# Will this change to a Trainium2 kernel pass its check?

The kernel runs 3 model parts in a row (lintf, moonenc, read2) on the 8 cores of one Trainium2 chip. It is written with Tile and Bass and kept as a source tree under src/, which a build step joins into one file. The check builds it, runs it in the instruction-level simulator with the race detector on, and compares the outputs with a reference. The source before the change passes.

## The change

~~~diff
--- a/src/moonenc/attend.py
+++ b/src/moonenc/attend.py
@@ -95,6 +95,7 @@
             out_of_psum(K, l, i)
         if i:
             values(K, l, i - 1)
+        spin(1)
     values(K, l, C.TILES - 1)
     divided(K, l)
     K.act.preload_act_table(AF.Gelu_apprx_tanh)
--- a/src/read2/config.py
+++ b/src/read2/config.py
@@ -6,8 +6,8 @@
 _WINDOWS = (
     ((5, "act"), (6, "dve"), (5, "act"), (6, "dve")),
     ((5, "act"), (7, "act"), (6, "act")), ((5, "act"), (7, "dve"), (6, "dve"), (5, "act"), (7, "dve")), ((5, "act"), (7, "act"), (6, "act")),
-    ((5, "act"), (7, "act"), (6, "act"), (5, "dve"), (7, "dve"), (6, "dve")), ((6, "act"), (7, "dve")),
-    ((6, "act"), (7, "dve"), (6, "act"), (7, "dve"), (6, "act"), (7, "dve"), (6, "act")),
+    ((5, "act"), (7, "act"), (6, "act"), (4, "dve"), (5, "act"), (7, "dve"), (6, "act"), (4, "dve"), (5, "dve"), (7, "act")),
+    ((6, "act"), (7, "dve")), ((6, "act"), (7, "dve"), (6, "dve")),
 )
 FILL = sum(_WINDOWS, ())
 _ENDS = [sum(map(len, _WINDOWS[: n + 1])) for n in range(len(_WINDOWS))]
--- a/src/read2/program.py
+++ b/src/read2/program.py
@@ -7,15 +7,16 @@
     K.dve.wait_ge(K.mm.dvC, 18)
     mlp.enter(K)
     fill.window(K, WINDOWS[4])
-    spin(8)
+    spin(1)
     mlp.hidden(K)
+    spin(4)
     mlp.partial(K)
     fill.window(K, WINDOWS[5])
     mlp.residual(K)
     spin(2)
     mlp.total(K)
     fill.window(K, WINDOWS[6])
-    spin(4)
+    spin(2)
 def leave(K):
     readout.run(K)
     combine.mixer(K)
~~~

## Review

The diff shows the names spin, FILL, WINDOWS and fill.window in its changed and context lines. Where in src are these names defined, imported and used?

~~~text
$ grep -rnE 'def spin|spin\(|FILL|WINDOWS|fill\.|import.*fill' src
src/schedule.py:14:from src.read2 import fill
src/schedule.py:17:from src.read2.config import FILL
src/schedule.py:65:        fill.wait_all(K, K.pool, len(FILL))
src/common/warm.py:2:def spin(pe, ident, bank, count):
src/moonenc/mlp.py:20:    warm.spin(pe, K.c.ident, banks.bank(K.pairs, 6), 2)
src/moonenc/mlp.py:34:    warm.spin(pe, K.c.ident, banks.bank(K.pairs, 6), 2)
src/moonenc/attend.py:79:    def spin(count):
src/moonenc/attend.py:80:        warm.spin(K.pe, K.c.ident, banks.bank(K.pairs, 7), count)
src/moonenc/attend.py:85:    spin(3)
src/moonenc/program.py:6:from src.read2 import fill
src/moonenc/program.py:7:from src.read2.config import WINDOWS
src/moonenc/program.py:15:    def spin(bank, count):
src/moonenc/program.py:16:        warm.spin(K.pe, K.c.ident, banks.bank(K.pairs, bank), count)
src/moonenc/program.py:22:    fill.wait_all(K, K.pe, WINDOWS[0].stop)
src/moonenc/program.py:27:            late.window(K, LC.LATE_WINDOWS[0])
src/moonenc/program.py:28:            spin(4, 2)
src/moonenc/program.py:30:            fill.window(K, WINDOWS[1])
src/moonenc/program.py:31:            spin(4, 4)
src/moonenc/program.py:33:        spin(4, 2)
src/moonenc/program.py:37:            late.window(K, LC.LATE_WINDOWS[1])
src/moonenc/program.py:38:            spin(0, 6)
src/moonenc/program.py:40:            late.wait_all(K, K.pe, LC.LATE_WINDOWS[1].stop)
src/moonenc/program.py:42:            fill.window(K, WINDOWS[2])
src/moonenc/program.py:43:            spin(0, 6)
src/moonenc/program.py:44:            fill.wait_all(K, K.pe, WINDOWS[2].stop)
src/moonenc/program.py:47:            late.window(K, LC.LATE_WINDOWS[2])
src/moonenc/program.py:48:            spin(0, 3)
src/moonenc/program.py:49:            mlp.merge(K, l, lambda: (late.window(K, LC.LATE_WINDOWS[3]), spin(0, 6)))
src/moonenc/program.py:54:            spin(0, 3)
src/moonenc/program.py:55:            mlp.merge(K, l, lambda: (fill.window(K, WINDOWS[3]), spin(0, 5), K.pe.wait_ge(K.lm.y, 3)))
src/moonenc/program.py:56:            fill.wait_all(K, K.pe, WINDOWS[3].stop)
src/read2/config.py:6:_WINDOWS = (
src/read2/config.py:12:FILL = sum(_WINDOWS, ())
src/read2/config.py:13:_ENDS = [sum(map(len, _WINDOWS[: n + 1])) for n in range(len(_WINDOWS))]
src/read2/config.py:14:WINDOWS = [range(end - len(w), end) for w, end in zip(_WINDOWS, _ENDS)]
src/read2/fill.py:7:    gaps.wait_all(engine, K.rm.fd, K.rm.fa, C.FILL, units)
src/read2/fill.py:12:        gaps.wait_bank(pe, K.rm.fd, K.rm.fa, C.FILL, u)
src/read2/fill.py:15:        out = banks.half(K.pairs, C.FILL[u][0])
src/read2/fill.py:24:        if C.FILL[u][1] != engine:
src/read2/fill.py:27:        src = banks.half(K.pairs, C.FILL[u][0])
(70 lines in all)
~~~

Terms: the old windows 4, 5 and 6 have 6+2+7=15 units, the new 10+2+3=15, so the list length stays. The new window 4 adds bank 4 entries. Hazards: bank 4 sharing, act/dve counts, engine order, output tile slots. What does fill.py do per unit on each engine?

~~~text
$ cat -n src/read2/fill.py | sed -n '1,60p'
1	from src.common import banks, gaps, mm
2	from src.common.names import AF, P
3	from src.common.stream import RING
4	from src.read2 import config as C
5	from src.order import N
6	def wait_all(K, engine, units):
7	    gaps.wait_all(engine, K.rm.fd, K.rm.fa, C.FILL, units)
8	def turns(K, units):
9	    pe, R = K.pe, K.r
10	    for u in units:
11	        g, b = (u // 4, u % 4) if u < 24 else (u - 24, 4)
12	        gaps.wait_bank(pe, K.rm.fd, K.rm.fa, C.FILL, u)
13	        load = N[f"r.tab{g}"]
14	        pe.wait_ge(K.ring[load % RING], 16 * (load // RING + 1))
15	        out = banks.half(K.pairs, C.FILL[u][0])
16	        if b < 4:
17	            pairs = [(out[:, t * P : (t + 1) * P], R.tab[:, g * C.TILES + t, b * P : (b + 1) * P]) for t in range(C.TILES)]
18	        else:
19	            pairs = [(out[64 * (t // 4) : 64 * (t // 4) + 64, (t % 4) * P : (t % 4 + 1) * P], R.tab[:, g * C.TILES + t, 512:]) for t in range(C.TILES)]
20	        mm.turn(pe, K.c.ident, pairs).then_inc(K.rm.fp, 1)
21	def out(K, units, engine):
22	    R = K.r
23	    for u in units:
24	        if C.FILL[u][1] != engine:
25	            continue
26	        g, b = (u // 4, u % 4) if u < 24 else (u - 24, 4)
27	        src = banks.half(K.pairs, C.FILL[u][0])
28	        dst, src = (R.tabT[:, C.SLOT[g], b, :], src) if b < 4 else (R.tab4[:, g, :], src[:, :512])
29	        if engine == "dve":
30	            K.dve.wait_ge(K.rm.fp, u + 1)
31	            K.dve.tensor_copy(dst, src).then_inc(K.rm.fd, 1)
32	        else:
33	            K.act.wait_ge(K.rm.fp, u + 1)
34	            K.act.activation(dst, src, AF.Copy).then_inc(K.rm.fa, 1)
35	def window(K, units):
36	    turns(K, units)
37	    out(K, units, "act")
38	    out(K, units, "dve")
~~~

The diff of read2's program.py shows mlp.enter before window 4 and mlp.hidden, partial, residual and total after it. Which banks do the stages of src/read2/mlp.py up to partial read and write, on which engines, behind which waits?

~~~text
$ cat -n src/read2/mlp.py | sed -n '1,80p'
1	from src.common import banks, exchange, mm, norm
2	from src.common.names import AF, OP
3	from src.common.stream import RING
4	from src.read2 import config as C
5	from src.order import N
6	def wait_load(K, engine, name):
7	    n = N["r." + name]
8	    engine.wait_ge(K.ring[n % RING], 16 * (n // RING + 1))
9	def inverse_rms(K, first, second, dv0, po0, meanwhile=None):
10	    dve, pool, R, T = K.dve, K.pool, K.r, K.rm
11	    mean, var = R.mv[:, 0:1], R.mv[:, 1:2]
12	    norm.moments(dve, R.st[:, 0:1], first, first.shape[-1])
13	    norm.moments(dve, R.st[:, 1:2], second, second.shape[-1]).then_inc(T.dv, 1)
14	    dve.wait_ge(T.dv, dv0 + 1)
15	    dve.bn_aggr(R.mv[:], R.st[:]).then_inc(T.dv, 1)
16	    dve.wait_ge(T.dv, dv0 + 2)
17	    dve.scalar_tensor_tensor(R.ms[:], mean, mean, var, OP.mult, OP.add).then_inc(T.dv, 1)
18	    dve.wait_ge(T.dv, dv0 + 3)
19	    dve.tensor_scalar(R.ms[:], R.ms[:], C.EPS, None, OP.add).then_inc(T.dv, 1)
20	    pool.wait_ge(T.dv, dv0 + 4)
21	    norm.inverse(pool, R.rstd[:], R.ms[:], K.c.half[: C.OWN]).then_inc(T.po, 1)
22	    if meanwhile:
23	        meanwhile()
24	    dve.wait_ge(T.po, po0 + 1)
25	def enter(K):
26	    dve, pool, R, T = K.dve, K.pool, K.r, K.rm
27	    inverse_rms(K, R.y, R.y[:, : C.EXTRA], 0, 0)
28	    wait_load(K, dve, "g_m")
29	    dve.scalar_tensor_tensor(R.h1[:, : C.WIDE], R.y, R.rstd[:], R.gain[:, 0, : C.WIDE], OP.mult, OP.mult)
30	    dve.scalar_tensor_tensor(R.h1[:, C.WIDE :], R.y[:, : C.EXTRA], R.rstd[:], R.gain[:, 0, C.WIDE :], OP.mult, OP.mult).then_inc(T.dv, 1)
31	    pool.wait_ge(T.dv, 5)
32	    exchange.gather(pool, R.h1A[:], R.h1[:], T.land_h1, T.sent, "R r c -> S (R r) c")
33	def hidden(K):
34	    pe, act, dve, R, T = K.pe, K.act, K.dve, K.r, K.rm
35	    x = R.h1A[:].rearrange("p (c b) -> p b c", b=C.KB)
36	    pe.wait_ge(T.land_h1, 16)
37	    turned = [banks.half(K.pairs, n)[: C.KP, :384] for n in range(2)]
38	    for n in range(2):
39	        mm.turn(pe, K.c.ident, [(turned[n][:, b * 128 : (b + 1) * 128], x[:, 3 * n + b, :]) for b in range(3)]).then_inc(T.pe, 1)
40	    dve.wait_ge(T.pe, 1)
41	    dve.tensor_copy(R.hT[:, 0:3, :].rearrange("p b t -> p (b t)"), turned[0]).then_inc(T.dv, 1)
42	    act.wait_ge(T.pe, 2)
43	    act.activation(R.hT[:, 3:6, :].rearrange("p b t -> p (b t)"), turned[1], AF.Copy).then_inc(T.ac, 1)
44	    for n in ("gate", "up"):
45	        wait_load(K, pe, n)
46	    pe.wait_ge(T.dv, 6)
47	    pe.wait_ge(T.ac, 1)
48	    acc = banks.bank(K.pairs, 2)
49	    mm.chain(pe, acc[:, : 2 * C.HID], [(R.hT[:, b, :], R.gu[:, b, :]) for b in range(C.KB)]).then_inc(T.pe, 1)
50	    act.wait_ge(T.pe, 3)
51	    act.activation(R.th[:], acc[:, : C.HID], AF.Tanh, scale=0.5).then_inc(T.ac, 1)
52	    dve.wait_ge(T.ac, 2)
53	    dve.scalar_tensor_tensor(R.th[:], R.th[:], 1.0, acc[:, : C.HID], OP.add, OP.mult).then_inc(T.dv, 1)
54	    dve.wait_ge(T.dv, 7)
55	    dve.scalar_tensor_tensor(R.hid[:], R.th[:], 0.5, acc[:, C.HID : 2 * C.HID], OP.mult, OP.mult).then_inc(T.dv, 1)
56	def partial(K):
57	    pe, act, dve, pool, R, T = K.pe, K.act, K.dve, K.pool, K.r, K.rm
58	    out = banks.half(K.pairs, 3)[: C.KP, :256]
59	    hid = R.hid[:].rearrange("p (c m) -> p m c", m=2)
60	    pe.wait_ge(T.dv, 8)
61	    mm.turn(pe, K.c.ident, [(out[:, m * 128 : (m + 1) * 128], hid[:, m, :]) for m in range(2)]).then_inc(T.pe, 1)
62	    dve.wait_ge(T.pe, 4)
63	    dve.tensor_copy(R.hidT[:].rearrange("p m t -> p (m t)"), out).then_inc(T.dv, 1)
64	    wait_load(K, pe, "wd")
65	    pe.wait_ge(T.dv, 9)
66	    for n in range(2):
67	        at = slice(n * C.HALF, (n + 1) * C.HALF)
68	        acc = banks.bank(K.pairs, 4 + n)[:, : C.HALF]
69	        mm.chain(pe, acc, [(R.hidT[:, m, :], R.wd[:, m, at]) for m in range(2)]).then_inc(T.pe, 1)
70	        if n == 0:
71	            dve.wait_ge(T.pe, 5)
72	            dve.tensor_copy(R.part[:, at], acc).then_inc(T.dv, 1)
73	        else:
74	            act.wait_ge(T.pe, 6)
75	            act.activation(R.part[:, at], acc, AF.Copy).then_inc(T.ac, 1)
76	    pool.wait_ge(T.dv, 10)
77	    pool.wait_ge(T.ac, 3)
78	    exchange.scatter(pool, R.ptA[:], R.part[:], T.land_pt, T.sent, "R (S r) c -> S (R r) c", r=C.OWN)
79	def residual(K):
80	    R, z = K.r, K.pairs[0][: C.OWN, :, : C.HALF]
~~~

fill.py line 12 calls wait_bank for each unit. Which earlier unit does wait_bank look for, and how does it turn it into a count of fd or fa?

~~~text
$ cat -n src/common/gaps.py | sed -n '1,40p'
1	def moved(table, u):
2	    engine = table[u][1]
3	    return engine, sum(e == engine for _, e in table[: u + 1])
4	def wait_out(engine, dve_mark, act_mark, table, u):
5	    by, count = moved(table, u)
6	    engine.wait_ge(dve_mark if by == "dve" else act_mark, count)
7	def wait_all(engine, dve_mark, act_mark, table, units):
8	    for by, mark in (("dve", dve_mark), ("act", act_mark)):
9	        engine.wait_ge(mark, sum(e == by for _, e in table[:units]))
10	def wait_bank(engine, dve_mark, act_mark, table, u):
11	    before = [w for w in range(u) if table[w][0] == table[u][0]]
12	    if before:
13	        wait_out(engine, dve_mark, act_mark, table, before[-1])
~~~

src/moonenc/program.py places windows 1 to 3. What stands last before read2 enters, and which waits are there?

~~~text
$ cat -n src/moonenc/program.py | sed -n '1,70p'
1	from src.common import banks, warm
2	from src.lintf import config as LC
3	from src.lintf import late
4	from src.moonenc import attend, mlp, normed, project
5	from src.moonenc import config as C
6	from src.read2 import fill
7	from src.read2.config import WINDOWS
8	def prepare(K):
9	    K.pool.memset(K.m.hM[96:, 3, :], 1.0).then_inc(K.mm.vec, 1)
10	    for n, t in enumerate((K.m.qT, K.m.kT)):
11	        K.pool.wait_ge(K.mm.vec, 3 + n)
12	        K.pool.memset(t[:], 0.0).then_inc(K.mm.vec, 1)
13	def run(K):
14	    M, T = K.m, K.mm
15	    def spin(bank, count):
16	        warm.spin(K.pe, K.c.ident, banks.bank(K.pairs, bank), count)
17	    for n, sends in (("ready", 1), ("mix", 1), ("h", 4), ("p", 4)):
18	        K.pool.wait_ge(getattr(K.lm, "out_" + n), 16 * sends)
19	    K.pool.sem_inc(T.vec, 1)
20	    for e in (K.pe, K.act, K.dve):
21	        e.wait_ge(T.vec, 6)
22	    fill.wait_all(K, K.pe, WINDOWS[0].stop)
23	    for l in range(2):
24	        K.dve.wait_ge(K.lm.y if l == 0 else T.dvC, 1 if l == 0 else C.DV_C)
25	        normed.rows(K, M.x0 if l == 0 else M.x[:], T.dvA, T.poA, l * C.PO_A, l * C.DV_A)
26	        if l == 0:
27	            late.window(K, LC.LATE_WINDOWS[0])
28	            spin(4, 2)
29	        else:
30	            fill.window(K, WINDOWS[1])
31	            spin(4, 4)
32	        normed.turned(K, M.hT, C.GAIN + 2 * l, 0, T.peA, T.acA, T.dvA, l * C.PE_A, l * C.AC_A, l * C.DV_A)
33	        spin(4, 2)
34	        project.sums(K, l)
35	        project.turn_by_position(K, l)
36	        if l == 0:
37	            late.window(K, LC.LATE_WINDOWS[1])
38	            spin(0, 6)
39	            late.send(K, 0)
40	            late.wait_all(K, K.pe, LC.LATE_WINDOWS[1].stop)
41	        else:
42	            fill.window(K, WINDOWS[2])
43	            spin(0, 6)
44	            fill.wait_all(K, K.pe, WINDOWS[2].stop)
45	        attend.run(K, l)
46	        if l == 0:
47	            late.window(K, LC.LATE_WINDOWS[2])
48	            spin(0, 3)
49	            mlp.merge(K, l, lambda: (late.window(K, LC.LATE_WINDOWS[3]), spin(0, 6)))
50	            late.send(K, 1)
51	            late.wait_all(K, K.pe, 12)
52	        else:
53	            late.total(K, 1)
54	            spin(0, 3)
55	            mlp.merge(K, l, lambda: (fill.window(K, WINDOWS[3]), spin(0, 5), K.pe.wait_ge(K.lm.y, 3)))
56	            fill.wait_all(K, K.pe, WINDOWS[3].stop)
57	        mlp.hidden(K, l)
58	        mlp.second(K, l)
~~~

The grep showed src/schedule.py line 65 waiting on the Pool engine for all fill units. How are the stages joined?

~~~text
$ cat -n src/schedule.py | sed -n '1,80p'
1	from types import SimpleNamespace
2	from src import order
3	from src.common import banks, exchange, stream
4	from src.common.consts import Consts
5	from src.common.names import AF, BF
6	from src.lintf import loads as lintf_loads
7	from src.lintf import program as lintf
8	from src.lintf.plan import Marks as LintfMarks
9	from src.lintf.plan import Plan as LintfPlan
10	from src.moonenc import loads as moonenc_loads
11	from src.moonenc import program as moonenc
12	from src.moonenc.plan import Marks as MoonencMarks
13	from src.moonenc.plan import Plan as MoonencPlan
14	from src.read2 import fill
15	from src.read2 import loads as read2_loads
16	from src.read2 import program as read2
17	from src.read2.config import FILL
18	from src.read2.plan import Marks as Read2Marks
19	from src.read2.plan import Plan as Read2Plan
20	def setup(tc, ins):
21	    nc = tc.nc
22	    K = SimpleNamespace(tc=tc, nc=nc, pe=nc.tensor, act=nc.scalar, dve=nc.vector, pool=nc.gpsimd, sp=nc.sync)
23	    K.pairs, K.ring, K.c = banks.place(nc), stream.ring(tc), Consts(nc)
24	    K.made, K.vec, K.end, K.end2, K.gone, K.gone2 = (tc.alloc_semaphore(n) for n in ("made", "vec", "end", "end2", "gone", "gone2"))
25	    K.l, K.lm = LintfPlan(nc), LintfMarks(tc)
26	    K.m, K.mm = MoonencPlan(nc, K.l.y), MoonencMarks(tc)
27	    K.r, K.rm = Read2Plan(nc, K.m.y), Read2Marks(tc)
28	    K.ins = {n: {k[len(n) + 1 :]: v for k, v in ins.items() if k.startswith(n + "_")} for n in ("lintf", "moonenc", "read2")}
29	    return K
30	def weights(K):
31	    loads = lintf_loads.loads(K.l, K.c, K.ins["lintf"]) | moonenc_loads.loads(K.m, K.c, K.ins["moonenc"]) | read2_loads.loads(K.r, K.ins["read2"])
32	    stream.run(K.act, K, order.EARLY, order.N, loads)
33	    stream.run(K.sp, K, order.FIRST, order.N, loads)
34	    pid = K.sp.partition_id()
35	    loads |= lintf_loads.own(K.l, K.ins["lintf"], pid) | moonenc_loads.own(K.c, K.ins["moonenc"], pid)
36	    stream.run(K.sp, K, order.OWN + order.REST, order.N, loads)
37	def spread_results(K, y0, y1):
38	    K.pool.wait_ge(K.rm.land_h2, 16)
39	    exchange.gather(K.pool, y0[:, :, :], K.l.y[:], K.rm.land_y0, K.rm.sent, "R p f -> S R p f")
40	    exchange.gather(K.pool, y1[:, :, :], K.m.y[:], K.rm.land_y1, K.rm.sent, "R p f -> S R p f")
41	    K.sp.wait_ge(K.rm.land_y0, 16)
42	    K.sp.wait_ge(K.rm.land_y1, 16)
43	    K.sp.sem_inc(K.gone, 1)
44	def placed(K):
45	    own = [getattr(K.r, n) for n in K.r.READOUT]
46	    found = []
47	    for plan in (K.c, K.l, K.m, K.r):
48	        for v in vars(plan).values():
49	            found += v if isinstance(v, list) else list(v.values()) if isinstance(v, dict) else [v]
50	    found = [t for t in found if hasattr(t, "alloc_name") and all(t is not o for o in own)]
51	    both = [K.c.ident, K.r.h2A, K.r.tab, K.r.tabT, K.r.tab4, *K.pairs]
52	    return [t[:] for t in found + K.pairs], [t[:] for t in own + both if t is not K.r.finA]
53	def run(tc, ins, outs):
54	    K = setup(tc, ins)
55	    nc = tc.nc
56	    y = [nc.dram_tensor(f"y{n}_all", [8, 96, width], BF) for n, width in ((0, 1024), (1, 416))]
57	    layers, readout_only = placed(K)
58	    with tc.tile_critical(name="layers", done={(K.end, 1): layers, (K.gone, 1): [t[:, :, :] for t in y]}):
59	        K.act.preload_act_table(AF.Exp)
60	        weights(K)
61	        lintf.run(K)
62	        moonenc.run(K)
63	        read2.enter(K)
64	        spread_results(K, *y)
65	        fill.wait_all(K, K.pool, len(FILL))
66	        K.pool.sem_inc(K.end, 1)
67	    for n in range(2):
68	        nc.sync.dma_start(outs[n].rearrange("(i s r) c -> s i r c", s=8, r=16), y[n][:, :, :].rearrange("s (i r) c -> s i r c", r=16))
69	    tc.no_sync_barrier()
70	    with tc.tile_critical(name="readout", done={(K.end2, 1): readout_only, (K.gone2, 1): [K.r.finA[:]]}):
71	        read2.leave(K)
72	        K.sp.wait_ge(K.rm.land_fin, 16)
73	        K.sp.sem_inc(K.gone2, 1)
74	        for n in ("qkv0", "qkv1", "mix0", "mix1"):
75	            K.pool.wait_ge(getattr(K.mm, "out_" + n), 16)
76	        K.pool.wait_ge(K.lm.out_b, 16 * 2)
77	        K.pool.wait_ge(K.rm.sent, 16 * 8)
78	        K.pool.sem_inc(K.end2, 1)
79	    nc.sync.dma_start(outs[2][:, :], K.r.finA[:])
~~~

gaps.py takes the last earlier unit of the bank, so counts follow the list. Open hazards: bytes of units 21 to 24, which now land before hidden. Where does src/read2/plan.py place tabT, tab4 and neighbours?

~~~text
$ cat -n src/read2/plan.py | sed -n '1,70p'
1	from src.common.arena import ZONES, Zone
2	from src.common.names import BF, F32, P
3	from src.read2.config import D, GROUPS, HID, KB, KP, OWN, TILES
4	class Plan:
5	    READOUT = ("stA", "pkA", "finA", "h2T", "pr", "pT", "o", "pack", "raw", "nm", "al", "gs", "stat", "cf", "cs", "small", "wide", "mixer", "fin")
6	    def __init__(self, nc, y):
7	        z = Zone(nc, "read", "r")
8	        self.gu = z.put("gu", [KP, KB, 2 * HID], BF)
9	        self.wd = z.put("wd", [KP, 2, D], BF)
10	        self.gain = z.put("gain", [OWN, 2, D], BF)
11	        self.h1A = z.put("h1A", [P, D], BF)
12	        self.ptA = z.put("ptA", [P, D], BF)
13	        self.h2A = z.put("h2A", [P, D], BF)
14	        self.stA = z.put("stA", [OWN, 8, 2], F32)
15	        self.tab = Zone(nc, "table", "r").put("tab", [P, GROUPS * TILES, D], BF)
16	        span = sum(ZONES[n][1] for n in ("mlp", "qkv", "x", "norm"))
17	        self.tabT = Zone(nc, "mlp", "r", span=span).put("tabT", [P, GROUPS, 4, 1024], BF)
18	        z = Zone(nc, "wo", "r")
19	        self.tab4 = z.put("tab4", [P, GROUPS, 512], BF)
20	        self.pkA = z.put("pkA", [P, D], BF)
21	        self.finA = z.put("finA", [P, D], BF)
22	        self.y = y[:OWN]
23	        z = Zone(nc, "turnw", "r")
24	        self.h1 = z.put("h1", [OWN, D], BF)
25	        self.hT = z.put("hT", [KP, KB, P], BF)
26	        self.th = z.put("th", [P, HID], F32)
27	        self.hid = z.put("hid", [P, HID], BF)
28	        self.hidT = z.put("hidT", [KP, 2, P], BF)
29	        self.part = z.put("part", [P, D], BF)
30	        self.h2 = z.put("h2", [OWN, D], BF)
31	        self.h2T = z.put("h2T", [P, 5, P], BF)
32	        self.pr = z.put("pr", [P, 2, 1024], BF)
33	        self.pT = z.put("pT", [P, 2, TILES, P], BF)
34	        self.o = z.put("o", [P, 2, D // 2], F32)
35	        self.pack = z.put("pack", [P, D], BF)
36	        self.st = z.put("st", [OWN, 2, 6], F32)
37	        self.mv = z.put("mv", [OWN, 2], F32)
38	        self.ms = z.put("ms", [OWN, 1], F32)
39	        self.rstd = z.put("rstd", [OWN, 1], F32)
40	        self.raw = z.put("raw", [P, 8], F32)
41	        self.nm = z.put("nm", [P, 8], F32)
42	        self.al = z.put("al", [P, 8], F32)
43	        self.gs = z.put("gs", [P, 8], F32)
44	        self.stat = z.put("stat", [P, 2], F32)
45	        self.cf = z.put("cf", [OWN, 8], F32)
46	        self.cs = z.put("cs", [OWN, 8], F32)
47	        self.small = z.put("small", [OWN, 8], F32)
48	        self.wide = z.put("wide", [OWN, 8, OWN], BF)
49	        self.mixer = z.put("mixer", [P, OWN], BF)
50	        self.fin = z.put("fin", [OWN, D], BF)
51	NAMES = ("pe", "ac", "dv", "po", "fp", "fd", "fa", "sc", "mx", "ex", "tn", "ev", "va", "acc", "peC", "acC", "dvC", "sent")
52	LANDS = ("h1", "pt", "h2", "st", "pk", "fin", "y0", "y1")
53	class Marks:
54	    def __init__(self, tc):
55	        for n in NAMES:
56	            setattr(self, n, tc.alloc_semaphore("r_" + n))
57	        for n in LANDS:
58	            setattr(self, "land_" + n, tc.alloc_semaphore("r_land_" + n, fresh=True))
~~~

tabT spans zones mlp, qkv, x and norm; tab4 opens zone wo (6 x 512 x 2 = 6144 bytes). Where does src/common/arena.py put these zones?

~~~text
$ cat -n src/common/arena.py | sed -n '1,45p'
1	ZONES = {}
2	BASE = 16512
3	def _lay(sizes):
4	    at = BASE
5	    for name, size in sizes:
6	        ZONES[name] = (at, size)
7	        at += size
8	_lay([("const", 6656), ("turnw", 37440), ("table", 55296), ("read", 13120),
9	      ("wo", 16384), ("mlp", 16384), ("qkv", 8192), ("x", 12288), ("norm", 12288), ("hid", 6144), ("keep", 28256)])
10	END = max(a + n for a, n in ZONES.values())
11	class Zone:
12	    def __init__(self, nc, zone, layer, span=None):
13	        self.nc, self.layer, (self.start, self.size) = nc, layer, ZONES[zone]
14	        self.size = span or self.size
15	        self.at = 0
16	    def put(self, name, shape, dtype, at=None):
17	        at = self.at if at is None else at
18	        n = 1
19	        for d in shape[1:]:
20	            n *= d
21	        n *= 4 if "32" in str(dtype) else 2
22	        assert at % 32 == 0 and at + n <= self.size, (name, at, n, self.size)
23	        self.at = at + (n + 31) // 32 * 32
24	        return self.nc.alloc_sbuf_tensor_at(f"{self.layer}_{name}", list(shape), dtype, offset=self.start + at)
~~~

src/read2/plan.py showed tabT and tab4 first in their zones. Which tiles of the lintf plan lie in zones wo, mlp, qkv, x and norm?

~~~text
$ grep -rnE 'Zone\(|put\(' src/lintf
src/lintf/plan.py:6:            return Zone(nc, name, "l")
src/lintf/plan.py:7:        self.x = zone("x").put("x", [P, 6, 1024], BF)
src/lintf/plan.py:8:        self.xh = zone("hid").put("xh", [P, 3, 1024], BF)
src/lintf/plan.py:9:        self.hT = zone("norm").put("hT", [P, 8, 768], BF)
src/lintf/plan.py:11:        self.wq, self.wk, self.wv = (z.put(n, [P, 8, P], BF) for n in ("wq", "wk", "wv"))
src/lintf/plan.py:12:        self.wo = zone("wo").put("wo", [P, 8, 1024], BF)
src/lintf/plan.py:14:        self.wd = z.put("wd", [P, 4, 1024], BF)
src/lintf/plan.py:15:        self.wu = z.put("wu", [P, 8, 512], BF)
src/lintf/plan.py:16:        self.h2A = zone("x").put("h2A", [P, 6144], BF)
src/lintf/plan.py:17:        self.got = zone("norm").put("got", [P, 6, 1024], BF)
src/lintf/plan.py:18:        self.hid = zone("hid").put("hid", [P, 4, 768], BF)
src/lintf/plan.py:19:        self.part = zone("wo").put("part", [P, 6, 1024], BF)
src/lintf/plan.py:21:        self.qT = z.put("qT", [P, 768], BF)
src/lintf/plan.py:22:        self.kT = z.put("kT", [P, 768], BF)
src/lintf/plan.py:23:        self.e = z.put("e", [P, 2, 384], F32)
src/lintf/plan.py:24:        self.xh2 = z.put("xh2", [96, 1024], BF, at=3072)
src/lintf/plan.py:26:        self.ktok = z.put("ktok", [P, 5, P], BF)
src/lintf/plan.py:27:        self.va = z.put("va", [P, 6, 2, 65], BF)
src/lintf/plan.py:28:        self.A = z.put("A", [P, 2, 6, P], BF)
src/lintf/plan.py:29:        self.state = z.put("state", [P, 5, 130], BF)
src/lintf/plan.py:30:        self.mix = z.put("mix", [P, 6, P], BF)
src/lintf/plan.py:31:        self.mixT = z.put("mixT", [P, 8, 6, 16], BF)
src/lintf/plan.py:32:        self.mixA = z.put("mixA", [P, 8, 96], BF)
src/lintf/plan.py:33:        self.xo = z.put("xo", [96, 1024], BF)
src/lintf/plan.py:34:        self.h2 = z.put("h2", [P, 6, 8, 16], BF)
src/lintf/plan.py:36:        self.x2 = z.put("x2", [96, 1024], F32)
src/lintf/plan.py:37:        self.y = z.put("y", [96, 1024], BF)
src/lintf/plan.py:38:        self.st = z.put("st", [P, 2, 2, 6], F32)
src/lintf/plan.py:39:        self.mv = z.put("mv", [P, 6, 2], F32)
src/lintf/plan.py:40:        self.rstd = z.put("rstd", [P, 6], F32)
src/lintf/plan.py:41:        self.nmr = z.put("nmr", [P, 3], F32)
src/lintf/plan.py:42:        self.den = z.put("den", [P, 6, 2], F32)
~~~

src/moonenc/program.py calls src/lintf/late.py, and schedule.py line 76 waits late on the out_b mark. Which tiles do late's total, send and window read and write?

~~~text
$ cat -n src/lintf/late.py | sed -n '1,60p'
1	from src.common import banks, exchange, gaps, mm
2	from src.common.names import AF, OP, P
3	from src.lintf import config as C
4	def columns(n):
5	    return slice(C.NEXT + C.LATE_N * n, C.NEXT + C.LATE_N * (n + 1))
6	def window(K, units):
7	    pe, act, dve, L, M = K.pe, K.act, K.dve, K.l, K.lm
8	    for u in units:
9	        i, at = u // 2, columns(u % 2)
10	        gaps.wait_bank(pe, M.bd, M.ba, C.LATE, u)
11	        acc = banks.bank(K.pairs, C.LATE[u][0])[:, : C.LATE_N]
12	        mm.chain(pe, acc, [(L.hid[:, m, i * P : (i + 1) * P], L.wd[:, m, at]) for m in range(4)]).then_inc(M.bp, 1)
13	        if C.LATE[u][1] == "dve":
14	            dve.wait_ge(M.bp, u + 1)
15	            dve.tensor_copy(L.part[:, i, at], acc).then_inc(M.bd, 1)
16	        else:
17	            act.wait_ge(M.bp, u + 1)
18	            act.activation(L.part[:, i, at], acc, AF.Copy).then_inc(M.ba, 1)
19	def send(K, half):
20	    pool, L, M = K.pool, K.l, K.lm
21	    pool.wait_ge(K.mm.land_qkv0, 16)
22	    gaps.wait_all(pool, M.bd, M.ba, C.LATE, 6 * half + 6)
23	    tiles, at = slice(3 * half, 3 * half + 3), slice(C.NEXT, C.D)
24	    mark = M.land_b1 if half else M.land_b0
25	    exchange.scatter(pool, L.got[:, tiles, at], L.part[:, tiles, at], mark, M.out_b, "R (S r) i c -> S (R r) i c", r=16)
26	def total(K, pair):
27	    pe, dve, L, M, c = K.pe, K.dve, K.l, K.lm, K.c
28	    pe.wait_ge(M.land_b0, 16)
29	    pe.wait_ge(M.land_b1, 16)
30	    row = slice(C.ROW_D, C.ROW_D + 1)
31	    for n in range(2):
32	        at = columns(n)
33	        pairs = [(c.ones[row, :96], c.rows[row, at])] + [(c.pick[:, 80 - 16 * i : 176 - 16 * i], L.got[:, i, at]) for i in range(6)]
34	        acc = banks.bank(K.pairs, 2 * pair + n)[:96, : C.LATE_N]
35	        mm.chain(pe, acc, pairs).then_inc(M.bs, 1)
36	        dve.wait_ge(M.bs, n + 1)
37	        dve.tensor_tensor(L.y[:, at], acc, L.x2[:, at], OP.add).then_inc(M.y, 1)
38	def wait_all(K, engine, units):
39	    gaps.wait_all(engine, K.lm.bd, K.lm.ba, C.LATE, units)
~~~

tabT slot 5 overlaps L.got, which PE reads before merge. L.part lies at offset 0 of wo, so unit 24 (bytes 0 to 1024) may meet send(0), which reads part columns from C.NEXT. What are NEXT, LATE_N and D?

~~~text
$ grep -rnE 'NEXT|LATE_N|^D\b|D =|D,|LATE' src/lintf
src/lintf/norm1.py:11:    vectors.turn(pe, c, psum, C.VEC, 4, C.D, 8).then_inc(K.vec, 1)
src/lintf/config.py:1:D, TILES, KB, EPS = 1024, 6, 8, 1e-5
src/lintf/config.py:6:NEXT, LATE_N = 416, 304
src/lintf/config.py:7:LATE = ((5, "act"), (7, "act"), (6, "act"), (5, "act"), (7, "dve"), (6, "act"), (5, "dve"), (7, "dve"), (4, "act"), (5, "dve"), (7, "act"), (6, "act"))
src/lintf/config.py:8:LATE_WINDOWS = (range(0, 3), range(3, 7), range(7, 10), range(10, 12))
src/lintf/config.py:12:ROW_O, ROW_D, ROW_QK = 0, 32, 96
src/lintf/mlp.py:38:    acc = banks.bank(K.pairs, DOWN[i % 3])[:, : C.NEXT]
src/lintf/mlp.py:39:    mm.chain(pe, acc, [(L.hid[:, m, i * P : (i + 1) * P], L.wd[:, m, : C.NEXT]) for m in range(4)]).then_inc(M.dn, 1)
src/lintf/mlp.py:42:        dve.tensor_copy(L.part[:, i, : C.NEXT], acc).then_inc(M.pd, 1)
src/lintf/mlp.py:45:        act.activation(L.part[:, i, : C.NEXT], acc, AF.Copy).then_inc(M.pa, 1)
src/lintf/mlp.py:51:    dst, src = L.got[:, i : i + n, : C.NEXT], L.part[:, i : i + n, : C.NEXT]
src/lintf/mlp.py:58:    row = slice(C.ROW_D, C.ROW_D + 1)
src/lintf/mlp.py:59:    mm.chain(pe, banks.bank(K.pairs, 2)[:96, : C.NEXT], [(c.ones[row, :96], c.rows[row, : C.NEXT])], stop=False)
src/lintf/mlp.py:65:    pairs = [(K.c.pick[:, 80 - 16 * i : 176 - 16 * i], L.got[:, i, : C.NEXT]) for i in range(i0, i0 + n)]
src/lintf/mlp.py:66:    m = mm.chain(pe, banks.bank(K.pairs, 2)[:96, : C.NEXT], pairs, start=False, stop=last)
src/lintf/mlp.py:73:    dve.tensor_tensor(L.y[:, : C.NEXT], banks.bank(K.pairs, 2)[:96, : C.NEXT], L.x2[:, : C.NEXT], OP.add).then_inc(M.y, 1)
src/lintf/merge.py:22:    vectors.turn(pe, c, gains, MC.VEC, 4, MC.D, MC.KB).then_inc(K.vec, 1)
src/lintf/late.py:5:    return slice(C.NEXT + C.LATE_N * n, C.NEXT + C.LATE_N * (n + 1))
src/lintf/late.py:10:        gaps.wait_bank(pe, M.bd, M.ba, C.LATE, u)
src/lintf/late.py:11:        acc = banks.bank(K.pairs, C.LATE[u][0])[:, : C.LATE_N]
src/lintf/late.py:13:        if C.LATE[u][1] == "dve":
src/lintf/late.py:22:    gaps.wait_all(pool, M.bd, M.ba, C.LATE, 6 * half + 6)
src/lintf/late.py:23:    tiles, at = slice(3 * half, 3 * half + 3), slice(C.NEXT, C.D)
src/lintf/late.py:30:    row = slice(C.ROW_D, C.ROW_D + 1)
src/lintf/late.py:34:        acc = banks.bank(K.pairs, 2 * pair + n)[:96, : C.LATE_N]
src/lintf/late.py:39:    gaps.wait_all(engine, K.lm.bd, K.lm.ba, C.LATE, units)
src/lintf/loads.py:29:        "l.b_mdown": _row(c.rows, C.ROW_D, ins["b_mdown"]),
~~~

NEXT is 416, so send(0) reads part tile 0 from byte 832, and unit 24 writes bytes 0 to 1024. late.send raises M.out_b, the mark of the scatter that reads L.part. Which lines of src wait on out_b or on land_b0 and land_b1, and so order that read before a write of tab4?

~~~text
$ grep -rnE 'out_b\b|land_b[01]|"out_|out_p|out_mix|out_qkv' src
src/schedule.py:75:            K.pool.wait_ge(getattr(K.mm, "out_" + n), 16)
src/schedule.py:76:        K.pool.wait_ge(K.lm.out_b, 16 * 2)
src/order.py:9:    ("lm", "land_mix", 16), ("lm", "out_mix", 16), "m.up0", "m.b_up0",
src/order.py:10:    ("lm", "land_h3", 16), ("lm", "out_h", 64), "r.tab0", "m.wq0", "m.wk0", "m.wv0", "m.wo0",
src/order.py:11:    ("lm", "land_p3", 16), ("lm", "out_p", 64), "m.dn0",
src/order.py:12:    ("mm", "land_qkv0", 16), ("mm", "out_qkv0", 16), "r.tab1", "m.wq1", "m.wk1", "m.wv1",
src/order.py:13:    ("mm", "land_mix0", 16), ("mm", "out_mix0", 16), "r.tab2", ("mm", "peC", 2), "m.wo1", ("mm", "peC", 7), "m.up1", "m.b_up1",
src/order.py:14:    ("mm", "peC", 8), "m.dn1", ("mm", "land_qkv1", 16), ("mm", "out_qkv1", 16), "r.tab3", "r.tab4",
src/order.py:15:    ("mm", "land_mix1", 16), ("mm", "out_mix1", 16), "r.tab5", "r.gate", "r.up", "r.wd", "r.g_m", "r.g_out",
src/moonenc/project.py:43:    exchange.scatter(pool, M.qkvA[:], src, T.land_qkv[l], getattr(T, f"out_qkv{l}"), "R (i r) S c -> S (R r) i c", r=16)
src/moonenc/plan.py:44:        self.out_qkv0, self.out_qkv1, self.out_mix0, self.out_mix1 = (tc.alloc_semaphore(f"m_out{n}") for n in range(4))
src/moonenc/attend.py:77:    exchange.scatter(pool, M.mixA[:], M.mix[:], T.land_mix[l], getattr(T, f"out_mix{l}"), "R (S r) i e -> S (i r) R e", r=16)
src/moonenc/program.py:18:        K.pool.wait_ge(getattr(K.lm, "out_" + n), 16 * sends)
src/lintf/mix.py:84:    exchange.scatter(pool, L.mixA[:], L.mixT[:].rearrange("p s i r -> p s (i r)"), M.land_mix, M.out_mix, "R p S f -> S p R f")
src/lintf/mlp.py:52:    exchange.scatter(pool, dst, src, getattr(M, f"land_p{p}"), M.out_p, "R (S r) i c -> S (R r) i c", r=16)
src/lintf/plan.py:43:NAMES = ("pe1", "ac1", "dv1", "po1", "pe2", "ac2", "dv2", "pe3", "ac3", "dv3", "po3", "up", "hid", "dn", "pd", "pa", "sm", "bp", "bd", "ba", "bs", "y", "ready", "out_ready", "out_mix", "out_h", "out_p", "out_b")
src/lintf/late.py:24:    mark = M.land_b1 if half else M.land_b0
src/lintf/late.py:25:    exchange.scatter(pool, L.got[:, tiles, at], L.part[:, tiles, at], mark, M.out_b, "R (S r) i c -> S (R r) i c", r=16)
src/lintf/late.py:28:    pe.wait_ge(M.land_b0, 16)
src/lintf/late.py:29:    pe.wait_ge(M.land_b1, 16)
~~~

Counts close on printed lines; unit 24 against the out_b scatter stays unordered by any wait that was read. Does the check report that pair as a race?

## Verdict

1. Windows 4, 5 and 6 go from 6, 2, 7 units to 10, 2, 3. Unit 24 (R.tab4[:, 0, :], ACT) moves from window 6 to window 4; bank 4 is new, and spins move.
2. Counts: gaps.py derives them from the list, and each bank's previous unit precedes in PE and evacuation order, so no cycle appears.
3. Bank 4: partial waits T.dv 9, behind the DVE evacuations of units 18 and 22 in program order.
4. tabT slot 5 (bytes 40960 to 49152 from the start of mlp) overlaps L.got; late.total reads it on PE before these turns.
5. tab4 group 0 covers bytes 0 to 1024 of wo. L.part starts there; late.send(0) reads tile 0 columns 416 to 1023, bytes 832 to 2048, so 192 bytes overlap. out_b is awaited in schedule.py line 76, after readout.
6. Before, unit 24 followed PE's land_h1 wait: each peer sends that after its land_b0 wait, so the read was over. Now window 4 precedes land_h1, and no such chain was found.
7. Heaviest risk: ACT overwrites a source still open. Still open: whether queue order (out_mix1 before tab5) counts; likely not. Data race.

Forecast: data race.

## The check

~~~text
tile_stack_lintf_moonenc_read2.py: 41 modules, 1656 lines
E   concourse.bass_interp.WorkerRaceCondition: Worker process crashed during simulation: 1 (exit code 1), 2 (exit code 1), 3 (exit code 1), 4 (exit code 1), 5 (exit code 1), 6 (exit code 1), 7 (exit code 1), 8 (exit code 1)
E   Worker 1 raised bass_rust.RaceCondition: Single-core race (core 0)
E   WRITE(timed_kernel/r_tab4_174) without proper synchronization with prior op READ(timed_kernel/l_part_117) that updates l_out_b to 16, but this WRITE only waited on l_out_b >= 0. The prior op reads the source of core 0's remote-DMA group 11: 8 of 8 directions arrived; core 0 semaphore 160: arrival value 2, this WRITE is ordered after 16; core 2 semaphore 160: arrival value 4, this WRITE is ordered after 0; core 6 semaphore 160: arrival value 6, this WRITE is ordered after 0; core 1 semaphore 160: arrival value 6, this WRITE is ordered after 0; core 3 semaphore 160: arrival value 4, this WRITE is ordered after 0; core 7 semaphore 160: arrival value 6, this WRITE is ordered after 0; core 5 semaphore 160: arrival value 6, this WRITE is ordered after 0; core 4 semaphore 160: arrival value 6, this WRITE is ordered after 0 (semaphore values counted in increments since the start of the program).
E   Prior Instruction I-1338 :  PL RemoteDMABroadcastHostgenTriggerAnt wait:S[l_ba]>=5 out=[dt.bfloat16@timed_kernel/l_got_115_set+416:[[6144, 128], [1024, 3], [1, 608]]] in=[dt.bfloat16@timed_kernel/l_part_117_set+416:[[6144, 128], [1024, 3], [1, 608]]] contiguous_bytes=1216 remote_sem=160 remote_sem_name=l_land_b0 local_sem_update=SyncUpdate(sync_type='semaphore', id=150, ant_name='l_out_b', update_mode='sem-add-imm', update_value=16, update_reg=None) src_stride_d=4194304 src_stride_i=262144 src_stride_j=2048 dst_stride_s=4194304 dst_stride_i=262144 dst_stride_j=2048 dim_i=16 dim_j=3 dst_shared=False cce=0 cce_dtype=0 replica_group_size=8 port_peer_only=False  layer=timed_kernel
E   Current Instruction I-2398 : ACT Activation wait:S[r_fp]>=25 out=[dt.bfloat16@timed_kernel/r_tab4_174_set:[[3072, 128], [1, 512]]] in=[dt.bfloat16@pair3_set+1024:[[2048, 128], [1, 512]], 0, 1, 0] func=ActivationFunctionType.Copy  update:S[r_fa]++1 layer=timed_kernel
E   Prior READ AP: PhysicalAccessPattern(ap=[[6144, 16], [1024, 3], [1, 608]], offset=416, dtype=dt.bfloat16, dynamic_ap_info=None, memref='timed_kernel/l_part_117', memsetref='timed_kernel/l_part_117_set', shape_register=None, bass_ap=None)
E   Current WRITE AP: PhysicalAccessPattern(ap=[[3072, 128], [1, 512]], offset=0, dtype=dt.bfloat16, dynamic_ap_info=None, memref='timed_kernel/r_tab4_174', memsetref='timed_kernel/r_tab4_174_set', shape_register=None, bass_ap=None)
E   Shadow view of prior READ:963
E   Shadow view of current WRITE:506
E   Prior Instruction Traceback:
E     File "test_sim_stack_lintf_moonenc_read2.py", line 1161, in test_tile_stack_lintf_moonenc_read2
E       _rtest()
E     File "test_sim_stack_lintf_moonenc_read2.py", line 867, in test_tile_stack_lintf_moonenc_read2
E       _ret = tile_stack_lintf_moonenc_read2_kernel(tc, ins, outs)
E     File "src/main.py:12, in tile_stack_lintf_moonenc_read2_kernel
E       schedule__run(tc, ins, outs)
E     File "src/schedule.py:62, in schedule__run
E       moonenc_program__run(K)
E     File "src/moonenc/program.py:39, in moonenc_program__run
E       lintf_late__send(K, 0)
E     File "src/lintf/late.py:25, in lintf_late__send
E       common_exchange__scatter(pool, L.got[:, tiles, at], L.part[:, tiles, at], mark, M.out_b, "R (S r) i c -> S (R r) i c", r=16)
E     File "src/common/exchange.py:2, in common_exchange__scatter
E       return pool.remote_dma_broadcast_einops(dst, src, remote_sem=recv, local_sem=local, rearrange=pattern, sizes=sizes or None)
E     File "concourse/bass.py", line 830, in remote_dma_broadcast_einops
E   Current Instruction Traceback:
E     File "test_sim_stack_lintf_moonenc_read2.py", line 1161, in test_tile_stack_lintf_moonenc_read2
E       _rtest()
E     File "test_sim_stack_lintf_moonenc_read2.py", line 867, in test_tile_stack_lintf_moonenc_read2
E       _ret = tile_stack_lintf_moonenc_read2_kernel(tc, ins, outs)
E     File "src/main.py:12, in tile_stack_lintf_moonenc_read2_kernel
E       schedule__run(tc, ins, outs)
E     File "src/schedule.py:63, in schedule__run
E       read2_program__enter(K)
E     File "src/read2/program.py:9, in read2_program__enter
E       read2_fill__window(K, read2_config__WINDOWS[4])
E     File "src/read2/fill.py:37, in read2_fill__window
E       read2_fill__out(K, units, "act")
E     File "src/read2/fill.py:34, in read2_fill__out
E       K.act.activation(dst, src, common_names__AF.Copy).then_inc(K.rm.fa, 1)
E   caused by RuntimeError: in instruction I-2398: OpDebugInfo(OpDebugInfoData { op_name: None, tensorizer_id: None, filename: Some("tile_stack_lintf_moonenc_read2.py"), lineno: Some(1112), bass_funcname: Some("read2_fill__out"), kernel_name: Some("test_tile_stack_lintf_moonenc_read2:timed_kernel"), 
E   (The other workers' errors are in this exception's `raised`, and on stderr.)
1 failed
~~~

## Finding the cause

The check answered that the write of r_tab4 in window 4 races with send(0)'s read of l_part, ordered after l_out_b 0. schedule.py line 76 shows that the two sends raise out_b to 32. Is a wait of PE on out_b 32 before window 4 enough to order the write?

The message names the ACT activation of unit 24 (wait r_fp 25, fill.py line 34), writing R.tab4[:, 0, :], against the remote DMA of late.send(K, 0), late.py line 25, reading L.part from column 416. Both tiles start at offset 0 of zone wo, so the two accesses share bytes 832 to 1024. The write is ordered after 0 on l_out_b, and after 0 on semaphore 160 (land_b0) of cores 1 to 7. The new window 4 line in src/read2/config.py set this off: its tenth entry brings unit 24 ahead of mlp.hidden. In the old list unit 24 stood in window 6, behind the PE waits on land_h1 and land_pt, which peers feed after their own land_b0 waits in late.total.

~~~diff
--- a/src/read2/program.py
+++ b/src/read2/program.py
@@ -6,6 +6,7 @@
         warm.spin(K.pe, K.c.ident, banks.bank(K.pairs, 3), count)
     K.dve.wait_ge(K.mm.dvC, 18)
     mlp.enter(K)
+    K.pe.wait_ge(K.lm.out_b, 16 * 2)
     fill.window(K, WINDOWS[4])
     spin(1)
     mlp.hidden(K)
~~~

The check likely passes. PE then starts window 4 after both sends have read L.part, and the evacuations inherit that order through fp. The value 32 needs both increments, so no single send can meet the wait. Both sends are issued before attend of layer 1, so no cycle of waits is expected.

~~~text
tile_stack_lintf_moonenc_read2.py: 41 modules, 1657 lines
Relative error of output 0 in the simulator: 3.094e-03
Relative error of output 1 in the simulator: 3.559e-03
Relative error of output 2 in the simulator: 8.994e-03
1 passed
~~~

## Why

In src/read2/config.py the new window 4 takes in unit 24, whose ACT copy in fill.py line 34 writes R.tab4[:, 0, :], bytes 0 to 1024 of zone wo. L.part starts at the same offset, and late.send(K, 0) reads its tile 0 from column 416, so the accesses share bytes 832 to 1024. The failing run raised RaceCondition on this pair: the write was ordered after 0 on l_out_b and on land_b0 of cores 1 to 7. With PE waiting for out_b 32 before window 4, the check passed; the new windows stayed. The runs do not isolate whether the land_h1 wait alone carried the order in the old source.

Unit 24's write over L.part's bytes held with PE's land_h1 wait or PE's out_b 32 wait ahead of it, and failed with neither ahead.

Read before the verdict: src/read2/fill.py:1-60, src/read2/mlp.py:1-80, src/common/gaps.py:1-40, src/moonenc/program.py:1-70, src/schedule.py:1-80, src/read2/plan.py:1-70, src/common/arena.py:1-45, src/lintf/late.py:1-60.
